# Will this change to a Trainium2 kernel pass its check?

The kernel runs 3 model parts in a row (beit, qwen317, starcoder3) on the 8 cores of one Trainium2 chip. It is written with Tile and Bass and kept as a source tree under src/, which a build step joins into one file. The check builds it, runs it in the instruction-level simulator with the race detector on, and compares the outputs with a reference. The source before the change passes.

## The change

~~~diff
--- /dev/null
+++ b/src/common/gains.py
@@ -0,0 +1,9 @@
+from src.common.types import AF, OP
+def merge(k, w, g, chunks, at):
+    nc, s = k.nc, k.s
+    for c in range(chunks):
+        b = c + chunks
+        nc.scalar.activation(w[:, b], w[:, b], AF.Copy, scale=g[:, b:b + 1]).then_inc(s.gw, 1)
+        nc.vector.wait_ge(s.gw, at + c + 1)
+        nc.vector.scalar_tensor_tensor(w[:, c], w[:, c], g[:, c:c + 1], w[:, b], op0=OP.mult, op1=OP.add).then_inc(s.gd, 1)
+
--- a/src/common/norm.py
+++ b/src/common/norm.py
@@ -60,15 +60,14 @@
 def rms_finish(k, at, x, g, d, eps, out):
     nc, s, n, q = k.nc, k.s, at.n, at.dve
     _, t, c = x.shape
-    many = out.shape[2] // c
-    xg = block(k.t.nx, t, many * c)
     across(k, n, q, t)
-    twice = x if many == 1 else x.unsqueeze(2).to_broadcast([128, t, many, c])
-    split = (lambda v: v) if many == 1 else (lambda v: v.rearrange("p t (m c) -> p t m c", m=many))
-    nc.vector.tensor_tensor(split(xg), twice, split(long(g, t)), op=OP.mult).then_inc(s.nd, 1)
+    if g is not None:
+        xg = block(k.t.nx, t, c)
+        nc.vector.tensor_tensor(xg, x, long(g, t), op=OP.mult).then_inc(s.nd, 1)
+        x, q = xg, q + 1
     rstd(k, at, n, t, d, eps)
     nc.vector.wait_ge(s.na, at.norm + 1)
-    nc.vector.wait_ge(s.nd, q + 1)
-    nc.vector.tensor_tensor(out, xg, wide(k.t.nrstd[:, :t], many * c), op=OP.mult).then_inc(s.nd, 1)
-    return at._replace(n=n + 1, norm=at.norm + 1, dve=q + 2)
+    nc.vector.wait_ge(s.nd, q)
+    nc.vector.tensor_tensor(out, x, wide(k.t.nrstd[:, :t], c), op=OP.mult).then_inc(s.nd, 1)
+    return at._replace(n=n + 1, norm=at.norm + 1, dve=q + 1)
 
--- a/src/common/sems.py
+++ b/src/common/sems.py
@@ -13,8 +13,8 @@
         bs=one("bs"), bm=one("bm"), br=one("br"), bx=one("bx"),
         sx=one("sx"), sr=one("sr"), sp=one("sp"),
         nd=one("nd"), na=one("na"),
-        ha=one("ha"), hm=one("hm"),
         rd=one("rd"), ra=one("ra"),
+        gw=one("gw"), gd=one("gd"),
         res=one("res"),
         end=many("end", 2),
         got=many("got", EXCHANGES), sent=many("sent", EXCHANGES),
--- a/src/common/types.py
+++ b/src/common/types.py
@@ -8,6 +8,4 @@
     soft: int = 0
     norm: int = 0
     dve: int = 0
-    hid: int = 0
-    xs: int = 0
 
--- a/src/qwen317/plan.py
+++ b/src/qwen317/plan.py
@@ -11,10 +11,11 @@
     *stack(arena.QWEN_W, 0, 4, ("qqkv_w", [128, 16, 512], BF), ("qo_w", [128, 2, 2048], BF)),
     *stack(arena.QWEN_W + 24_576, 0, 5, ("qgu_w", [128, 2, 16, 768], BF), ("qdown_w", [128, 6, 2048], BF)),
     *stack(A + 62_720, 0, 4, ("qcg", [128, 2, 3, 128], F32), ("qsg", [128, 2, 3, 128], F32), ("qcs", [128, 2, 2, 64], BF), ("qg", [128, 2, 128], BF)),
-    *stack(A + 42_752, 3, 5, ("qhall", [128, 256, 16], BF)),
+    *stack(A + 42_752, 3, 4, ("qz", [128, 256, 8], BF)),
+    *stack(A + 42_752, 5, 5, ("qhall", [128, 256, 16], BF)),
     *stack(A + 10_240, 4, 5, ("qgot", [128, 2, 2048], BF), ("qx", [128, 32, 16], F32)),
     *stack(A + 24_576, 4, 5, ("qpart", [128, 2, 2048], BF)),
-    *stack(A + 50_944, 3, 5, ("qhs", [128, 32, 16], BF)),
+    *stack(A + 50_944, 3, 5, ("qhs", [128, 32, 16], BF), ("qzs", [128, 32, 8], BF)),
     *stack(arena.BEIT_W, 4, 4, ("qn", [128, 2, 3, 128], F32), ("qsw", [128, 2, 3, 128], F32), ("qrot", [128, 2, 384], BF), ("qjunk", [128, 2, 3, 128], BF), ("qv", [128, 2, 3, 128], F32), ("qkt", [128, 3, 256], BF),
            ("qval", [128, 2, 128], BF), ("qp", [128, 4, 256], BF), ("qpts", [128, 2, 512], BF), ("qmix", [128, 2, 256], BF)),
     *stack(A, 5, 5, ("qact", [128, 2, 768], F32), ("qhr", [128, 2, 768], BF)),
--- a/src/qwen317/qkv.py
+++ b/src/qwen317/qkv.py
@@ -1,14 +1,13 @@
 from src.common.arena import narrow16, wide
 from src.common.evac import by_act
 from src.common.matmul import accumulate, flip
-from src.common.stream import landed
 from src.common.types import AF, OP
 def product(k, at, m, x):
     nc, s, t, w = k.nc, k.s, k.t, at.w
     nc.tensor.wait_ge(s.got[x], 16)
-    landed(k, nc.tensor, "qwq", "qwk", "qwv")
+    nc.tensor.wait_ge(s.gd, 8)
     nc.tensor.wait_ge(s.fw[w % 2], 2 * (w // 2))
-    accumulate(k, wide(k, w)[:, :512], lambda j: t.qhall[:, m * 128:m * 128 + 128, j], lambda j: t.qqkv_w[:, j, :], 16).then_inc(s.pw, 2)
+    accumulate(k, wide(k, w)[:, :512], lambda j: t.qz[:, m * 128:m * 128 + 128, j], lambda j: t.qqkv_w[:, j, :], 8).then_inc(s.pw, 2)
     nc.scalar.wait_ge(s.pw, 2 * w + 2)
     nc.scalar.copy(t.qn[:, m].rearrange("t h d -> t (h d)"), wide(k, w)[:, :384]).then_inc(s.ra, 1)
     nc.scalar.copy(t.qval[:, m, :], wide(k, w)[:, 384:512]).then_inc(s.fw[w % 2], 2)
@@ -25,7 +24,7 @@
     nc.scalar.wait_ge(s.ra, ra + 2)
     nc.scalar.activation(ms, ms, AF.Exp, scale=-0.5).then_inc(s.ra, 1)
     nc.vector.wait_ge(s.ra, ra)
-    nc.vector.wait_ge(s.cd, 13)
+    nc.vector.wait_ge(s.cd, 14)
     nc.vector.tensor_tensor(sw[:, :, :64], qk[:, :, 64:], t.qsg[:, m, :, :64], op=OP.mult)
     nc.vector.tensor_tensor(sw[:, :, 64:], qk[:, :, :64], t.qsg[:, m, :, 64:], op=OP.mult)
     nc.vector.tensor_tensor(v, qk, t.qcg[:, m], op=OP.mult).then_inc(s.rd, 1)
--- a/src/qwen317/tables.py
+++ b/src/qwen317/tables.py
@@ -2,7 +2,7 @@
 from src.qwen317.config import SCALE
 def build(k):
     nc, s, t = k.nc, k.s, k.t
-    nc.vector.tensor_copy(t.qvecf[:], t.qvec[:])
+    nc.vector.tensor_copy(t.qvecf[:], t.qvec[:]).then_inc(s.cd, 1)
     for m in range(2):
         for h in range(3):
             g = t.qg[:, h // 2]
--- a/src/qwen317/tokens.py
+++ b/src/qwen317/tokens.py
@@ -4,9 +4,9 @@
 from src.qwen317.plan import vec
 def arrive(k, at, x, y):
     nc, s, t = k.nc, k.s, k.t
-    at = norm.rms_finish(k, at, y, vec(k, "qwen317_g_a"), 1024, 0, t.qhs[:])
+    at = norm.rms_finish(k, at, y, None, 1024, 0, t.qzs[:])
     nc.gpsimd.wait_ge(s.nd, at.dve)
-    exchange.gather(k, x, spread(t.qhall[:]), t.qhs[:].rearrange("p (m t) c -> p m (t c)", t=16))
+    exchange.gather(k, x, spread(t.qz[:]), t.qzs[:].rearrange("p (m t) c -> p m (t c)", t=16))
     return at
 def keep(k, at, y):
     nc, s, t = k.nc, k.s, k.t
@@ -22,10 +22,9 @@
     nc.vector.tensor_tensor(t.qx[:, own, :], t.qx[:, own, :], sums, op=OP.add).then_inc(s.fn[n % 4], 1)
     nc.vector.wait_ge(s.fn[n % 4], n // 4 + 1)
     return norm.rms_sum(k, at._replace(n=n + 1), t.qx[:, own, :])
-def enter_finish(k, at, m, x, sent):
+def enter_finish(k, at, m, x):
     nc, s, t = k.nc, k.s, k.t
     own = slice(16 * m, 16 * m + 16)
-    nc.vector.wait_ge(s.sent[sent], 16)
     at = norm.rms_finish(k, at, t.qx[:, own, :], vec(k, "qwen317_g_m"), 2048, 0, t.qhs[:, own, :])
     nc.gpsimd.wait_ge(s.nd, at.dve)
     exchange.gather(k, x, spread(t.qhall[:])[:, m:m + 1], t.qhs[:, own, :].rearrange("p (m t) c -> p m (t c)", t=16))
--- a/src/schedule.py
+++ b/src/schedule.py
@@ -2,7 +2,9 @@
 from src.beit import attention as b_attn, mlp as b_mlp, plan as beit, qkv as b_qkv, residual as b_res
 from src.common import arena, consts, exchange, norm, sems, stream, vectors
 from src.common.evac import by_act, by_dve
+from src.common.gains import merge
 from src.common.rows import rows
+from src.common.stream import landed
 from src.common.types import At, BF, F32
 from src.common.warm import warm
 from src.qwen317 import attention as q_attn, mlp as q_mlp, plan as qwen, qkv as q_qkv, tables, tokens as q_tok
@@ -54,7 +56,7 @@
     stream.issue(k, beit.loads(k, 1))
     stream.issue(k, qwen.loads(k, 0))
     stream.issue(k, qwen.loads(k, 1, (s.got[7], 16)))
-    stream.issue(k, qwen.loads(k, 2, (s.got[12], 16)))
+    stream.issue(k, qwen.loads(k, 2))
 def section(k):
     nc, s, t = k.nc, k.s, k.t
     begin(k)
@@ -75,7 +77,6 @@
     at = b_mlp.enter_center(k, at, last)
     warm(k, at.n, 2)
     at = b_mlp.enter_finish(k, at, 3, last)
-    tables.build(k)
     at = b_mlp.enter_sum(k, at, (2,), rest)
     warm(k, at.n, 3)
     at = b_mlp.enter_center(k, at, rest)
@@ -92,6 +93,11 @@
         at = b_mlp.turn(k, at, i, made[m])
         at = b_mlp.down(k, at, m, i, n, i)
     b_mlp.send(k, 5, last, (at.w - 2, at.w - 1))
+    tables.build(k)
+    for eng in (nc.scalar, nc.vector):
+        eng.wait_ge(s.cd, 13)
+        landed(k, eng, "qwq", "qwk", "qwv")
+    merge(k, t.qqkv_w, qwen.vec(k, "qwen317_g_a"), 8, 0)
     for m in (0, 1):
         made[m] = at.n
         at = b_mlp.up(k, at, m, 4)
@@ -145,13 +151,13 @@
         warm(k, at.n, 3)
         at = q_tok.enter_sum(k, at, m, 9 + m)
         warm(k, at.n, 2)
-        at = q_tok.enter_finish(k, at, m, 11 + m, 7)
+        at = q_tok.enter_finish(k, at, m, 11 + m)
     at = rows(k, at, t.by[:], t.brows[:], by_done, (by_act, by_act))
     y0_ends = (at.n - 2, at.n - 1)
     warm(k, at.n, 4)
     nc.gpsimd.wait_ge(s.got[12], 16)
     publish(k, 8, k.y[0], t.brows[:], y0_ends)
-    stream.issue(k, star.loads(k, 0, (beit_done, attention_done)))
+    stream.issue(k, star.loads(k, 0, (beit_done, attention_done, (s.got[12], 16))))
     made = []
     for m in range(2):
         at = q_mlp.up(k, at, m, 11 + m)
~~~

## Review

The diff moves the tables.build call in src/schedule.py, adds merge, and changes the gate of the third qwen group. The first question is what order schedule.py gives to loads and engine work around these places.

~~~text
$ cat -n src/schedule.py | sed -n '1,80p'
1	from types import SimpleNamespace
2	from src.beit import attention as b_attn, mlp as b_mlp, plan as beit, qkv as b_qkv, residual as b_res
3	from src.common import arena, consts, exchange, norm, sems, stream, vectors
4	from src.common.evac import by_act, by_dve
5	from src.common.rows import rows
6	from src.common.types import At, BF, F32
7	from src.common.warm import warm
8	from src.qwen317 import attention as q_attn, mlp as q_mlp, plan as qwen, qkv as q_qkv, tables, tokens as q_tok
9	from src.starcoder3 import mlp as s_mlp, plan as star, tokens as s_tok
10	def run(tc, ins, outs):
11	    nc = tc.nc
12	    base = -(-nc.sbuf_base // 32) * 32
13	    with nc.sbuf_tensor("arena", [128, arena.SBUF // 2], BF), nc.psum_tensor("psum", [128, 4096], F32) as psum:
14	        t = arena.place(nc, base, consts.ROWS + beit.ROWS + qwen.ROWS + star.ROWS)
15	        k = SimpleNamespace(tc=tc, nc=nc, ins=ins, outs=outs, s=sems.take(tc), t=t, psum=psum, load={}, dmas=0)
16	        k.y = [nc.dram_tensor(f"y{i}", list(outs[i].shape), BF) for i in range(2)]
17	        tensors = lambda names: [getattr(t, n)[:] for n in names] + [psum[:, :]]
18	        done = {(k.s.end[0], 3): tensors(n for n in vars(t) if n not in star.LATE)}
19	        done |= {(k.s.got[x], 16): [y[:, :]] for x, y in zip((8, 17), k.y)}
20	        with tc.tile_critical(name="first", done=done):
21	            at = section(k)
22	            finish(k, 0, (nc.tensor, nc.scalar, nc.vector))
23	        for out, y in zip(outs, k.y):
24	            nc.sync.dma_start(out[:, :], y[:, :])
25	        done = {(k.s.end[1], 4): tensors(n for n in star.USED if n[:4] != "sout")}
26	        done |= {(k.s.got[24 + i], 16): [getattr(t, f"sout{i}")[:]] for i in range(6)}
27	        with tc.tile_critical(name="last", done=done):
28	            star_mlp(k, at)
29	            finish(k, 1, (nc.tensor, nc.scalar, nc.vector, nc.gpsimd))
30	        for m in range(2):
31	            for i in range(3):
32	                nc.sync.dma_start(outs[2][128 * m:128 * m + 128, 1024 * i:1024 * i + 1024], getattr(t, f"sout{3 * m + i}")[:])
33	def finish(k, i, engines):
34	    for eng in engines:
35	        eng.drain().then_inc(k.s.end[i], 1)
36	def begin(k):
37	    nc, s, t = k.nc, k.s, k.t
38	    stream.issue(k, beit.loads(k, 0))
39	    vectors.load(k, nc.scalar, s.vec, t.bvec, [f"beit_{n}" for n in beit.VECTORS[:2]])
40	    for i, n in enumerate("qkv"):
41	        nc.scalar.dma_start(t.bbias[:, i * 128:i * 128 + 128], k.ins[f"beit_b_{n}"][:].unsqueeze(0)).then_inc(s.vec, 16)
42	    norm.table(k)
43	    consts.build(k)
44	    nc.tensor.wait_ge(s.cp, 2)
45	    nc.tensor.wait_ge(s.cd, 6)
46	    warm(k, 0, 20)
47	    vectors.load(k, nc.gpsimd, s.vec2, t.bvec[:, 16:], [f"beit_{n}" for n in beit.VECTORS[2:]])
48	    nc.gpsimd.dma_start(t.brow[:], k.ins["beit_b_up"][:].unsqueeze(0)).then_inc(s.vec2, 16)
49	    vectors.load(k, nc.gpsimd, s.vec2, t.qvec, qwen.VECTORS)
50	    qwen.small(k, nc.gpsimd)
51	    for row, n in ((t.srow, "up"), (t.sbias, "down")):
52	        nc.gpsimd.dma_start(row[:], k.ins[f"starcoder3_b_{n}"][:].unsqueeze(0)).then_inc(s.vec2, 16)
53	    k.pid = nc.sync.partition_id()
54	    stream.issue(k, beit.loads(k, 1))
55	    stream.issue(k, qwen.loads(k, 0))
56	    stream.issue(k, qwen.loads(k, 1, (s.got[7], 16)))
57	    stream.issue(k, qwen.loads(k, 2, (s.got[12], 16)))
58	def section(k):
59	    nc, s, t = k.nc, k.s, k.t
60	    begin(k)
61	    at, turned = b_qkv.run(k, At())
62	    b_qkv.vectors(k)
63	    at = b_res.start(k, at)
64	    nc.gpsimd.wait_ge(s.pn, at.n)
65	    exchange.grant(k, 0)
66	    nc.gpsimd.wait_ge(s.credit[0], 16)
67	    b_attn.ready(k, turned)
68	    at = b_attn.run(k, at, (3, 4, 0, 1, 2), {3: (0, (3,)), 4: (1, (4,)), 2: (2, (0, 1, 2))})
69	    return beit_mlp(k, at)
70	def beit_mlp(k, at):
71	    nc, s, t = k.nc, k.s, k.t
72	    last, rest, made = (3, 4), (0, 1, 2), {}
73	    at = b_mlp.enter_sum(k, at, (0, 1), last)
74	    warm(k, at.n, 2)
75	    at = b_mlp.enter_center(k, at, last)
76	    warm(k, at.n, 2)
77	    at = b_mlp.enter_finish(k, at, 3, last)
78	    tables.build(k)
79	    at = b_mlp.enter_sum(k, at, (2,), rest)
80	    warm(k, at.n, 3)
~~~

Lines 54-57 queue the loads in order, the third qwen group gated on got[12]; tables.build stood at line 78. From the lines of schedule.py that follow: where do beit_done, attention_done, arrive and the exchanges 6 to 12 stand relative to the merge point?

~~~text
$ cat -n src/schedule.py | sed -n '81,160p'
81	    at = b_mlp.enter_center(k, at, rest)
82	    nc.tensor.wait_ge(s.vec2, b_qkv.VEC2)
83	    made[3] = at.n
84	    at = b_mlp.up(k, at, 3, 3)
85	    at = b_mlp.enter_finish(k, at, 4, rest)
86	    b_mlp.activate(k, 0, made[3])
87	    made[4] = at.n
88	    at = b_mlp.up(k, at, 4, 3)
89	    b_mlp.activate(k, 1, made[4])
90	    for i, m in enumerate(last):
91	        n = at.n
92	        at = b_mlp.turn(k, at, i, made[m])
93	        at = b_mlp.down(k, at, m, i, n, i)
94	    b_mlp.send(k, 5, last, (at.w - 2, at.w - 1))
95	    for m in (0, 1):
96	        made[m] = at.n
97	        at = b_mlp.up(k, at, m, 4)
98	        b_mlp.activate(k, 2 + m, made[m])
99	    y = t.by[:, 48:, :]
100	    norm.table(k)
101	    at = b_mlp.leave(k, at, 5, last)
102	    at = norm.rms_sum(k, at, y)
103	    n = at.n
104	    at = b_mlp.turn(k, at, 2, made[0])
105	    at = b_mlp.down(k, at, 0, 2, n, 2)
106	    at = q_tok.arrive(k, at, 7, y)
107	    made[2] = at.n
108	    at = b_mlp.up(k, at, 2, 4)
109	    b_mlp.activate(k, 4, made[2])
110	    for i, m in ((3, 1), (4, 2)):
111	        n = at.n
112	        at = b_mlp.turn(k, at, i, made[m])
113	        at = b_mlp.down(k, at, m, i, n, 2)
114	    b_mlp.send(k, 6, rest, range(at.w - 3, at.w))
115	    exchange.grant(k, 1)
116	    warm(k, at.n, 8)
117	    return qwen_layer(k, at, y, (s.pw, 2 * at.w))
118	def publish(k, x, y, out, ends):
119	    for n in ends:
120	        k.nc.gpsimd.wait_ge(k.s.fn[n % 4], n // 4 + 1)
121	    exchange.gather_rows(k, x, y[:, :].rearrange("(m r p) f -> m r p f", p=16, r=8), out)
122	def qwen_layer(k, at, y, beit_done):
123	    nc, s, t = k.nc, k.s, k.t
124	    u = at.soft
125	    norm.table(k)
126	    for m in range(2):
127	        at = q_qkv.product(k, at, m, 7)
128	        at = q_qkv.rotate(k, at, m)
129	    nc.gpsimd.wait_ge(s.credit[1], 16)
130	    for m in range(2):
131	        n = at.n
132	        at = q_qkv.turn(k, at, m)
133	        at = q_attn.score(k, at, m, n)
134	    for m in range(2):
135	        at = q_attn.mix(k, at, m, u + 2 * m)
136	        if m == 0:
137	            for eng in (nc.scalar, nc.vector):
138	                eng.wait_ge(s.sent[6], 16)
139	        at = q_attn.project(k, at, m, at.n - 1, 9 + m)
140	    attention_done = (s.pw, 2 * at.w)
141	    at = q_tok.keep(k, at, y)
142	    at = b_mlp.leave(k, at, 6, (0, 1, 2))
143	    by_done = (s.nd, at.dve)
144	    for m in range(2):
145	        warm(k, at.n, 3)
146	        at = q_tok.enter_sum(k, at, m, 9 + m)
147	        warm(k, at.n, 2)
148	        at = q_tok.enter_finish(k, at, m, 11 + m, 7)
149	    at = rows(k, at, t.by[:], t.brows[:], by_done, (by_act, by_act))
150	    y0_ends = (at.n - 2, at.n - 1)
151	    warm(k, at.n, 4)
152	    nc.gpsimd.wait_ge(s.got[12], 16)
153	    publish(k, 8, k.y[0], t.brows[:], y0_ends)
154	    stream.issue(k, star.loads(k, 0, (beit_done, attention_done)))
155	    made = []
156	    for m in range(2):
157	        at = q_mlp.up(k, at, m, 11 + m)
158	        made.append(at.w - 1)
159	    stream.issue(k, star.loads(k, 1, ((s.pw, 2 * at.w),)))
160	    nc.sync.wait_ge(s.got[16], 16)
~~~

The diff also edits src/qwen317/plan.py, where qz, qzs and qhall are placed. Which bytes and phases do the qwen tiles take, and which loads form groups 0, 1 and 2, including the one that lost its got[12] gate?

~~~text
$ cat -n src/qwen317/plan.py | sed -n '1,60p'
1	from src.common import arena
2	from src.common.arena import stack
3	from src.common.stream import by_features, by_rows
4	from src.common.types import BF, F32
5	VECTORS = ("qwen317_g_a", "qwen317_g_m", "starcoder3_g_m", "starcoder3_b_m")
6	STARTS = (0, 16, 32, 56, 80)
7	A = arena.ACTS
8	ROWS = [
9	    *stack(4_096, 0, 9, ("qvec", [128, 80], BF), ("qvecf", [128, 80], F32), ("qms", [128, 2, 3], F32), ("qy", [128, 32, 16], BF)),
10	    *stack(A + 62_720, 5, 9, ("qrows", [32, 2048], BF)),
11	    *stack(arena.QWEN_W, 0, 4, ("qqkv_w", [128, 16, 512], BF), ("qo_w", [128, 2, 2048], BF)),
12	    *stack(arena.QWEN_W + 24_576, 0, 5, ("qgu_w", [128, 2, 16, 768], BF), ("qdown_w", [128, 6, 2048], BF)),
13	    *stack(A + 62_720, 0, 4, ("qcg", [128, 2, 3, 128], F32), ("qsg", [128, 2, 3, 128], F32), ("qcs", [128, 2, 2, 64], BF), ("qg", [128, 2, 128], BF)),
14	    *stack(A + 42_752, 3, 5, ("qhall", [128, 256, 16], BF)),
15	    *stack(A + 10_240, 4, 5, ("qgot", [128, 2, 2048], BF), ("qx", [128, 32, 16], F32)),
16	    *stack(A + 24_576, 4, 5, ("qpart", [128, 2, 2048], BF)),
17	    *stack(A + 50_944, 3, 5, ("qhs", [128, 32, 16], BF)),
18	    *stack(arena.BEIT_W, 4, 4, ("qn", [128, 2, 3, 128], F32), ("qsw", [128, 2, 3, 128], F32), ("qrot", [128, 2, 384], BF), ("qjunk", [128, 2, 3, 128], BF), ("qv", [128, 2, 3, 128], F32), ("qkt", [128, 3, 256], BF),
19	           ("qval", [128, 2, 128], BF), ("qp", [128, 4, 256], BF), ("qpts", [128, 2, 512], BF), ("qmix", [128, 2, 256], BF)),
20	    *stack(A, 5, 5, ("qact", [128, 2, 768], F32), ("qhr", [128, 2, 768], BF)),
21	    *stack(A + 20_480, 5, 5, ("qhidt", [128, 2, 768], BF)),
22	]
23	def loads(k, part, gate=None):
24	    ins, t = k.ins, k.t
25	    if part == 0:
26	        for n, a, b in (("q", 0, 256), ("k", 256, 384), ("v", 384, 512)):
27	            w = ins[f"qwen317_w_{n}"].rearrange("(h p j) n -> h p j n", p=128, j=8)
28	            yield f"qw{n}", [(t.qqkv_w[:, 8 * h:8 * h + 8, a:b], w[h]) for h in range(2)], gate
29	        yield "qo_w", by_rows(t.qo_w, ins["qwen317_w_o"], 1024), gate
30	    if part < 2:
31	        n = ("gate", "up")[part]
32	        yield f"qw{n}", [d for h in range(2) for d in by_features(t.qgu_w[:, part, 8 * h:8 * h + 8, :], ins[f"qwen317_w_{n}"], h)], gate
33	    else:
34	        yield "qdown", by_rows(t.qdown_w, ins["qwen317_w_down"], 1024), gate
35	def small(k, eng):
36	    ins, t, sem = k.ins, k.t, k.s.vec2
37	    for i, n in enumerate(("cos", "sin")):
38	        eng.dma_start(t.qcs[:, i], ins[f"qwen317_{n}"].rearrange("(m t) d -> t m d", t=128)).then_inc(sem, 16)
39	    for i, n in enumerate(("g_qn", "g_kn")):
40	        eng.dma_start(t.qg[:, i], ins[f"qwen317_{n}"][:].unsqueeze(0).to_broadcast([128, 128])).then_inc(sem, 16)
41	def vec(k, name):
42	    i = VECTORS.index(name)
43	    return k.t.qvecf[:, STARTS[i]:STARTS[i + 1]]
~~~

plan.py lines 14, 17 and 34 place qhall and qhs and gate qdown; qvecf, qcg and qsg sit at lines 9 and 13. Which tiles of the qwen317 and starcoder3 plans share bytes with qzs, qz, qdown, qcg and qvecf, and in which phases?

~~~text
$ grep -rnE 'stack\(|^ +\(\"|^[A-Z_, ]+ = |def (stack|place)' src
src/main.py:2:ALL = ("core_a", "core_b", "hbm")
src/starcoder3/config.py:1:TILES = 2
src/starcoder3/config.py:2:WIDTH, HIDDEN, CHUNKS = 3072, 768, 24
src/starcoder3/config.py:3:EPS = 1
src/starcoder3/plan.py:5:A, Q = arena.ACTS, arena.QWEN_W
src/starcoder3/plan.py:6:ROWS = [
src/starcoder3/plan.py:7:    *stack(14_848, 0, 9, ("srow", [1, 768], BF)),
src/starcoder3/plan.py:8:    *stack(6_144, 0, 9, ("sbias", [1, 3072], BF)),
src/starcoder3/plan.py:9:    *stack(arena.BEIT_W, 5, 7, ("sup0_w", [128, 16, 768], BF)),
src/starcoder3/plan.py:10:    *stack(Q, 5, 7, ("sup1_w", [128, 8, 768], BF), ("sdown0_w", [128, 2, 3072], BF)),
src/starcoder3/plan.py:11:    *stack(Q + 24_576, 6, 7, ("shall", [128, 256, 24], BF), ("sdown1_w", [128, 4, 3072], BF), ("sgot", [128, 2, 3072], BF)),
src/starcoder3/plan.py:12:    *stack(A + 33_280, 6, 7, ("sx", [128, 32, 24], F32), ("shs", [128, 32, 24], BF), ("shr", [128, 2, 768], BF)),
src/starcoder3/plan.py:13:    *stack(A, 7, 7, ("spart", [128, 2, 3072], BF), ("shidt", [128, 2, 768], BF)),
src/starcoder3/plan.py:14:    *stack(A + 18_432, 7, 7, ("srows", [16, 6, 1024], BF)),
src/starcoder3/plan.py:15:    *stack(A + 42_752, 7, 7, *((f"sout{i}", [128, 1024], BF) for i in range(6))),
src/starcoder3/plan.py:17:LATE = ("sgot", "spart", "shidt", "srows", "shr", *(f"sout{i}" for i in range(6)))
src/starcoder3/plan.py:18:USED = (*LATE, "srow", "sbias", "shall", "sup0_w", "sup1_w", "sdown0_w", "sdown1_w", "ident", "sel", "one", "qrows")
src/qwen317/config.py:1:TILES = 2
src/qwen317/config.py:2:HEADS, DIM = 2, 128
src/qwen317/config.py:3:WIDTH, HIDDEN = 2048, 768
src/qwen317/config.py:4:SCALE = 0.088388348
src/qwen317/config.py:5:EPS = 0
src/qwen317/plan.py:5:VECTORS = ("qwen317_g_a", "qwen317_g_m", "starcoder3_g_m", "starcoder3_b_m")
src/qwen317/plan.py:6:STARTS = (0, 16, 32, 56, 80)
src/qwen317/plan.py:7:A = arena.ACTS
src/qwen317/plan.py:8:ROWS = [
src/qwen317/plan.py:9:    *stack(4_096, 0, 9, ("qvec", [128, 80], BF), ("qvecf", [128, 80], F32), ("qms", [128, 2, 3], F32), ("qy", [128, 32, 16], BF)),
src/qwen317/plan.py:10:    *stack(A + 62_720, 5, 9, ("qrows", [32, 2048], BF)),
src/qwen317/plan.py:11:    *stack(arena.QWEN_W, 0, 4, ("qqkv_w", [128, 16, 512], BF), ("qo_w", [128, 2, 2048], BF)),
src/qwen317/plan.py:12:    *stack(arena.QWEN_W + 24_576, 0, 5, ("qgu_w", [128, 2, 16, 768], BF), ("qdown_w", [128, 6, 2048], BF)),
src/qwen317/plan.py:13:    *stack(A + 62_720, 0, 4, ("qcg", [128, 2, 3, 128], F32), ("qsg", [128, 2, 3, 128], F32), ("qcs", [128, 2, 2, 64], BF), ("qg", [128, 2, 128], BF)),
src/qwen317/plan.py:14:    *stack(A + 42_752, 3, 5, ("qhall", [128, 256, 16], BF)),
src/qwen317/plan.py:15:    *stack(A + 10_240, 4, 5, ("qgot", [128, 2, 2048], BF), ("qx", [128, 32, 16], F32)),
src/qwen317/plan.py:16:    *stack(A + 24_576, 4, 5, ("qpart", [128, 2, 2048], BF)),
src/qwen317/plan.py:17:    *stack(A + 50_944, 3, 5, ("qhs", [128, 32, 16], BF)),
src/qwen317/plan.py:18:    *stack(arena.BEIT_W, 4, 4, ("qn", [128, 2, 3, 128], F32), ("qsw", [128, 2, 3, 128], F32), ("qrot", [128, 2, 384], BF), ("qjunk", [128, 2, 3, 128], BF), ("qv", [128, 2, 3, 128], F32), ("qkt", [128, 3, 256], BF),
src/qwen317/plan.py:19:           ("qval", [128, 2, 128], BF), ("qp", [128, 4, 256], BF), ("qpts", [128, 2, 512], BF), ("qmix", [128, 2, 256], BF)),
src/qwen317/plan.py:20:    *stack(A, 5, 5, ("qact", [128, 2, 768], F32), ("qhr", [128, 2, 768], BF)),
src/qwen317/plan.py:21:    *stack(A + 20_480, 5, 5, ("qhidt", [128, 2, 768], BF)),
src/common/arena.py:3:SBUF = 212_640
(82 lines in all)
~~~

The diff moves tables.build, whose increments on cd the new waits of 13 and 14 count, and drops a wait on sent[7]. Where in src do s.cd, s.vec2, s.sent and qvec appear?

~~~text
$ grep -rnE 's\.cd|sent\[|vec2|VEC2|qvec|s\.gw|s\.gd|s\.h[am]\b|\.hid|\.xs\b|qhs|qhall|qcs|rms_finish|landed\(' src
src/starcoder3/mlp.py:11:    landed(k, nc.tensor, "sup")
src/starcoder3/mlp.py:27:    landed(k, nc.tensor, "sdown0", "sdown1")
src/qwen317/tokens.py:7:    at = norm.rms_finish(k, at, y, vec(k, "qwen317_g_a"), 1024, 0, t.qhs[:])
src/qwen317/tokens.py:9:    exchange.gather(k, x, spread(t.qhall[:]), t.qhs[:].rearrange("p (m t) c -> p m (t c)", t=16))
src/qwen317/tokens.py:28:    nc.vector.wait_ge(s.sent[sent], 16)
src/qwen317/tokens.py:29:    at = norm.rms_finish(k, at, t.qx[:, own, :], vec(k, "qwen317_g_m"), 2048, 0, t.qhs[:, own, :])
src/qwen317/tokens.py:31:    exchange.gather(k, x, spread(t.qhall[:])[:, m:m + 1], t.qhs[:, own, :].rearrange("p (m t) c -> p m (t c)", t=16))
src/qwen317/tables.py:5:    nc.vector.tensor_copy(t.qvecf[:], t.qvec[:])
src/qwen317/tables.py:12:                nc.vector.scalar_tensor_tensor(t.qcg[:, m, h, here], t.qcs[:, 0, m], scale, g[:, here], op0=OP.mult, op1=OP.mult)
src/qwen317/tables.py:13:                last = nc.vector.scalar_tensor_tensor(t.qsg[:, m, h, here], t.qcs[:, 1, m], sign, g[:, there], op0=OP.mult, op1=OP.mult)
src/qwen317/tables.py:14:    last.then_inc(s.cd, 1)
src/qwen317/mlp.py:11:        landed(k, nc.tensor, f"qw{name}")
src/qwen317/mlp.py:15:            accumulate(k, bank, lambda j: t.qhall[:, m * 128:m * 128 + 128, j], lambda j: t.qgu_w[:, i, j, cols], 16).then_inc(s.pw, 1)
src/qwen317/mlp.py:29:    landed(k, nc.tensor, "qdown")
src/qwen317/mlp.py:31:    nc.scalar.wait_ge(s.sent[sent], 16)
src/qwen317/mlp.py:32:    nc.vector.wait_ge(s.sent[sent], 16)
src/qwen317/plan.py:9:    *stack(4_096, 0, 9, ("qvec", [128, 80], BF), ("qvecf", [128, 80], F32), ("qms", [128, 2, 3], F32), ("qy", [128, 32, 16], BF)),
src/qwen317/plan.py:13:    *stack(A + 62_720, 0, 4, ("qcg", [128, 2, 3, 128], F32), ("qsg", [128, 2, 3, 128], F32), ("qcs", [128, 2, 2, 64], BF), ("qg", [128, 2, 128], BF)),
src/qwen317/plan.py:14:    *stack(A + 42_752, 3, 5, ("qhall", [128, 256, 16], BF)),
src/qwen317/plan.py:17:    *stack(A + 50_944, 3, 5, ("qhs", [128, 32, 16], BF)),
src/qwen317/plan.py:36:    ins, t, sem = k.ins, k.t, k.s.vec2
src/qwen317/plan.py:38:        eng.dma_start(t.qcs[:, i], ins[f"qwen317_{n}"].rearrange("(m t) d -> t m d", t=128)).then_inc(sem, 16)
src/qwen317/plan.py:43:    return k.t.qvecf[:, STARTS[i]:STARTS[i + 1]]
src/qwen317/attention.py:44:    landed(k, nc.tensor, "qo_w")
src/qwen317/qkv.py:9:    landed(k, nc.tensor, "qwq", "qwk", "qwv")
src/qwen317/qkv.py:11:    accumulate(k, wide(k, w)[:, :512], lambda j: t.qhall[:, m * 128:m * 128 + 128, j], lambda j: t.qqkv_w[:, j, :], 16).then_inc(s.pw, 2)
src/qwen317/qkv.py:28:    nc.vector.wait_ge(s.cd, 13)
src/schedule.py:45:    nc.tensor.wait_ge(s.cd, 6)
src/schedule.py:47:    vectors.load(k, nc.gpsimd, s.vec2, t.bvec[:, 16:], [f"beit_{n}" for n in beit.VECTORS[2:]])
src/schedule.py:48:    nc.gpsimd.dma_start(t.brow[:], k.ins["beit_b_up"][:].unsqueeze(0)).then_inc(s.vec2, 16)
src/schedule.py:49:    vectors.load(k, nc.gpsimd, s.vec2, t.qvec, qwen.VECTORS)
src/schedule.py:52:        nc.gpsimd.dma_start(row[:], k.ins[f"starcoder3_b_{n}"][:].unsqueeze(0)).then_inc(s.vec2, 16)
src/schedule.py:82:    nc.tensor.wait_ge(s.vec2, b_qkv.VEC2)
src/schedule.py:138:                eng.wait_ge(s.sent[6], 16)
src/schedule.py:184:            eng.wait_ge(k.s.sent[x], 16)
src/schedule.py:195:        k.nc.gpsimd.wait_ge(k.s.sent[x], 16)
src/schedule.py:197:        k.nc.gpsimd.wait_ge(k.s.credit_sent[c], 16)
src/common/norm.py:60:def rms_finish(k, at, x, g, d, eps, out):
src/common/stream.py:14:def landed(k, eng, *names):
src/common/consts.py:21:    nc.vector.memset(t.zeros[:], 0.0).then_inc(s.cd, 1)
(70 lines in all)
~~~

The moved call is tables.build, at line 78 of schedule.py. Which engines run it, what does it wait on, and how many increments does it make on cd?

~~~text
$ cat -n src/qwen317/tables.py | sed -n '1,30p'
1	from src.common.types import OP
2	from src.qwen317.config import SCALE
3	def build(k):
4	    nc, s, t = k.nc, k.s, k.t
5	    nc.vector.tensor_copy(t.qvecf[:], t.qvec[:])
6	    for m in range(2):
7	        for h in range(3):
8	            g = t.qg[:, h // 2]
9	            scale = SCALE if h < 2 else 1.0
10	            for a, sign in ((0, -scale), (64, scale)):
11	                here, there = slice(a, a + 64), slice(64 - a, 128 - a)
12	                nc.vector.scalar_tensor_tensor(t.qcg[:, m, h, here], t.qcs[:, 0, m], scale, g[:, here], op0=OP.mult, op1=OP.mult)
13	                last = nc.vector.scalar_tensor_tensor(t.qsg[:, m, h, here], t.qcs[:, 1, m], sign, g[:, there], op0=OP.mult, op1=OP.mult)
14	    last.then_inc(s.cd, 1)
~~~

qkv.py in the diff waits on cd and got, and the merge point calls landed. What does stream.py do for issue and landed, which semaphore and count does each load carry, and which engine waits at a gate?

~~~text
$ cat -n src/common/stream.py | sed -n '1,60p'
1	from src.common.sems import LOADS
2	def issue(k, loads):
3	    nc, ring = k.nc, k.s.ld
4	    for name, dmas, gate in loads:
5	        if gate is not None:
6	            nc.sync.wait_ge(*gate)
7	        for dst, src in dmas:
8	            i = k.dmas
9	            if i >= LOADS:
10	                nc.sync.wait_ge(ring[i % LOADS], 16 * (i // LOADS))
11	            nc.sync.dma_start(dst, src).then_inc(ring[i % LOADS], 16)
12	            k.dmas = i + 1
13	        k.load[name] = (k.dmas - min(len(dmas), LOADS), k.dmas)
14	def landed(k, eng, *names):
15	    for name in names:
16	        for i in range(*k.load[name]):
17	            eng.wait_ge(k.s.ld[i % LOADS], 16 * (i // LOADS + 1))
18	def by_features(dst, w, h):
19	    rows = w.rearrange("(h p j) n -> h j p n", p=128, j=8)
20	    return [(dst[:, j, :], rows[h, j]) for j in range(8)]
21	def by_rows(dst, w, cols):
22	    rows = w.rearrange("(c p) n -> c p n", p=128)
23	    return [(dst[:, c, a:a + cols], rows[c, :, a:a + cols]) for c in range(rows.shape[0]) for a in range(0, w.shape[1], cols)]
~~~

tables.py line 14 makes one cd increment, made two by the diff; stream.py lines 4-12 put every gate on sync. The placement and cd lists were cut short. Which beit tiles lie beside A+51,968, and where else is cd raised or awaited?

~~~text
$ grep -rnE '^ROWS|\*stack\((BEIT|A|arena|Q|B|[0-9]|W|ACTS)[^)]*, [0-9], [0-4], |^(SBUF|ACTS|BEIT_W|QWEN_W|A|B|LOADS|VEC2|EXCHANGES)\b|\.cd\b|s\.got\[7\]' src
src/starcoder3/plan.py:5:A, Q = arena.ACTS, arena.QWEN_W
src/starcoder3/plan.py:6:ROWS = [
src/qwen317/tables.py:14:    last.then_inc(s.cd, 1)
src/qwen317/plan.py:7:A = arena.ACTS
src/qwen317/plan.py:8:ROWS = [
src/qwen317/plan.py:11:    *stack(arena.QWEN_W, 0, 4, ("qqkv_w", [128, 16, 512], BF), ("qo_w", [128, 2, 2048], BF)),
src/qwen317/plan.py:13:    *stack(A + 62_720, 0, 4, ("qcg", [128, 2, 3, 128], F32), ("qsg", [128, 2, 3, 128], F32), ("qcs", [128, 2, 2, 64], BF), ("qg", [128, 2, 128], BF)),
src/qwen317/plan.py:18:    *stack(arena.BEIT_W, 4, 4, ("qn", [128, 2, 3, 128], F32), ("qsw", [128, 2, 3, 128], F32), ("qrot", [128, 2, 384], BF), ("qjunk", [128, 2, 3, 128], BF), ("qv", [128, 2, 3, 128], F32), ("qkt", [128, 3, 256], BF),
src/qwen317/qkv.py:28:    nc.vector.wait_ge(s.cd, 13)
src/schedule.py:45:    nc.tensor.wait_ge(s.cd, 6)
src/schedule.py:56:    stream.issue(k, qwen.loads(k, 1, (s.got[7], 16)))
src/common/arena.py:3:SBUF = 212_640
src/common/consts.py:3:ROWS = stack(
src/common/consts.py:21:    nc.vector.memset(t.zeros[:], 0.0).then_inc(s.cd, 1)
src/common/consts.py:22:    nc.vector.memset(t.ones[:], 1.0).then_inc(s.cd, 1)
src/common/consts.py:23:    nc.vector.memset(t.one[:], 1.0).then_inc(s.cd, 1)
src/common/consts.py:24:    nc.vector.memset(t.eps[:, 0:1], 1e-6).then_inc(s.cd, 1)
src/common/consts.py:25:    nc.vector.memset(t.eps[:, 1:2], 1e-5).then_inc(s.cd, 1)
src/common/consts.py:28:        nc.vector.tensor_reduce(t.sel[:], t.ident[:].rearrange("k (r p) -> k p r", p=16), axis=AX.X, op=OP.add).then_inc(s.cd, 1)
src/common/sems.py:2:LOADS = 10
src/common/sems.py:3:EXCHANGES = 44
src/beit/plan.py:7:ROWS = [
src/beit/plan.py:11:    *stack(arena.BEIT_W, 0, 3, ("bqkv_w", [128, 3, 8, 128], BF), ("bo_w", [128, 1024], BF), ("bup_w", [128, 8, 512], BF), ("bdown_w", [128, 4, 1024], BF)),
src/beit/plan.py:12:    *stack(arena.ACTS, 0, 0, ("bx", [128, 5, 1024], BF), ("bh0", [128, 8, 640], BF), ("bxn", [128, 2, 1024], BF)),
src/beit/plan.py:13:    *stack(arena.ACTS, 1, 4, ("bgot", [128, 5, 1024], BF)),
src/beit/plan.py:14:    *stack(arena.ACTS + 10_240, 1, 3, ("bhall", [128, 640, 8], BF)),
src/beit/plan.py:15:    *stack(arena.ACTS + 20_480, 1, 1, ("bpts", [128, 2, 640], BF), ("bmix", [128, 128], BF)),
src/beit/plan.py:16:    *stack(arena.ACTS + 24_576, 0, 3, ("bpart", [128, 5, 1024], BF)),
src/beit/plan.py:17:    *stack(arena.ACTS + 34_816, 0, 4, ("bxt", [128, 80, 8], F32), ("bhs", [128, 80, 8], BF)),
src/beit/plan.py:18:    *stack(arena.ACTS + 38_656, 0, 1, ("bqkv", [128, 5, 384], BF), ("bqkt", [128, 3, 640], BF), ("bpos", [128, 2, 1152], BF), ("bp", [128, 2, 2, 640], BF)),
src/beit/plan.py:19:    *stack(arena.ACTS + 38_656, 2, 3, ("bhr", [128, 2, 512], BF), ("bhidt", [128, 2, 512], BF)),
src/beit/plan.py:20:    *stack(arena.ACTS + 56_064, 0, 0, ("bxr", [80, 1024], BF), ("bbias", [1, 384], BF)),
src/beit/plan.py:21:    *stack(12_288, 0, 0, ("bbiasf", [128, 384], F32)),
src/beit/plan.py:23:    *stack(16_384, 3, 4, ("by", [128, 80, 8], BF)),
src/beit/plan.py:24:    *stack(arena.ACTS + 60_160, 3, 4, ("brows", [80, 1024], BF)),
src/beit/ln.py:13:    nc.scalar.wait_ge(s.cd, 6)
src/beit/qkv.py:16:    nc.vector.tensor_copy(t.bvecf[:, :16], t.bvec[:, :16]).then_inc(s.cd, 1)
src/beit/qkv.py:38:    nc.vector.tensor_copy(t.bvecf[:, 16:], t.bvec[:, 16:]).then_inc(s.cd, 1)
src/beit/qkv.py:39:    nc.vector.wait_ge(s.cd, 10)
src/beit/qkv.py:40:    nc.vector.tensor_tensor(t.lsbo[:], vec(k, "ls_a"), vec(k, "b_o"), op=OP.mult).then_inc(s.cd, 1)
(45 lines in all)
~~~

In the diff star.loads gets a third gate. How does the star and beit code use the gates and the vec2 and vec waits?

~~~text
$ grep -rnE 'gates?\b|\bVEC2?\b|s\.vec2?\b|def grant|def load\(|def build|credit\[' src
src/main.py:10:        "qwen317_w_gate": cols, "qwen317_w_up": cols, "qwen317_w_down": rows,
src/starcoder3/plan.py:19:def loads(k, part, gates):
src/starcoder3/plan.py:21:    for gate in gates:
src/starcoder3/plan.py:22:        k.nc.sync.wait_ge(*gate)
src/qwen317/tables.py:3:def build(k):
src/qwen317/mlp.py:9:    for i, name in enumerate(("gate", "up")):
src/qwen317/plan.py:23:def loads(k, part, gate=None):
src/qwen317/plan.py:28:            yield f"qw{n}", [(t.qqkv_w[:, 8 * h:8 * h + 8, a:b], w[h]) for h in range(2)], gate
src/qwen317/plan.py:29:        yield "qo_w", by_rows(t.qo_w, ins["qwen317_w_o"], 1024), gate
src/qwen317/plan.py:31:        n = ("gate", "up")[part]
src/qwen317/plan.py:32:        yield f"qw{n}", [d for h in range(2) for d in by_features(t.qgu_w[:, part, 8 * h:8 * h + 8, :], ins[f"qwen317_w_{n}"], h)], gate
src/qwen317/plan.py:34:        yield "qdown", by_rows(t.qdown_w, ins["qwen317_w_down"], 1024), gate
src/qwen317/plan.py:36:    ins, t, sem = k.ins, k.t, k.s.vec2
src/schedule.py:39:    vectors.load(k, nc.scalar, s.vec, t.bvec, [f"beit_{n}" for n in beit.VECTORS[:2]])
src/schedule.py:41:        nc.scalar.dma_start(t.bbias[:, i * 128:i * 128 + 128], k.ins[f"beit_b_{n}"][:].unsqueeze(0)).then_inc(s.vec, 16)
src/schedule.py:47:    vectors.load(k, nc.gpsimd, s.vec2, t.bvec[:, 16:], [f"beit_{n}" for n in beit.VECTORS[2:]])
src/schedule.py:48:    nc.gpsimd.dma_start(t.brow[:], k.ins["beit_b_up"][:].unsqueeze(0)).then_inc(s.vec2, 16)
src/schedule.py:49:    vectors.load(k, nc.gpsimd, s.vec2, t.qvec, qwen.VECTORS)
src/schedule.py:52:        nc.gpsimd.dma_start(row[:], k.ins[f"starcoder3_b_{n}"][:].unsqueeze(0)).then_inc(s.vec2, 16)
src/schedule.py:66:    nc.gpsimd.wait_ge(s.credit[0], 16)
src/schedule.py:82:    nc.tensor.wait_ge(s.vec2, b_qkv.VEC2)
src/schedule.py:129:    nc.gpsimd.wait_ge(s.credit[1], 16)
src/common/stream.py:4:    for name, dmas, gate in loads:
src/common/stream.py:5:        if gate is not None:
src/common/stream.py:6:            nc.sync.wait_ge(*gate)
src/common/consts.py:7:def build(k):
src/common/vectors.py:1:def load(k, eng, sem, dst, names):
src/common/exchange.py:13:def grant(k, c):
src/common/exchange.py:14:    return k.nc.gpsimd.remote_sem_update_broadcast(remote_sem=k.s.credit[c], local_sem=k.s.credit_sent[c])
src/common/softmax.py:8:    nc.vector.tensor_reduce(mx, scores, axis=AX.X, op=OP.max, negate=True).then_inc(s.sx, 1)
src/beit/qkv.py:9:VEC, VEC2 = 16 * 5, 16 * 17
src/beit/qkv.py:15:    nc.vector.wait_ge(s.vec, VEC)
src/beit/qkv.py:37:    nc.vector.wait_ge(s.vec2, VEC2)
src/beit/qkv.py:44:    nc.tensor.wait_ge(s.vec, VEC)
src/build.py:158:def load(name):
~~~

star/plan.py lines 21-22 wait on every gate, so got[12] is kept for star loads; bp at A+50,944 is limited to phases 0-1. The cd list was cut. What completes it, do ha, hm, hid or xs survive, which sent waits exist, and is AF.Copy with a tile scale used?

~~~text
$ grep -rnE 's\.h[am]\b|\bhid=|\.hid\b|\bxs=|\.xs\b|sent\[|for x in|s\.cd\b|def spread|AF\.Copy|[^_]scale=[a-z]' src
src/qwen317/tokens.py:28:    nc.vector.wait_ge(s.sent[sent], 16)
src/qwen317/tokens.py:42:def spread(hall):
src/qwen317/tables.py:14:    last.then_inc(s.cd, 1)
src/qwen317/mlp.py:31:    nc.scalar.wait_ge(s.sent[sent], 16)
src/qwen317/mlp.py:32:    nc.vector.wait_ge(s.sent[sent], 16)
src/qwen317/qkv.py:28:    nc.vector.wait_ge(s.cd, 13)
src/schedule.py:45:    nc.tensor.wait_ge(s.cd, 6)
src/schedule.py:138:                eng.wait_ge(s.sent[6], 16)
src/schedule.py:183:        for x in (13, 14):
src/schedule.py:184:            eng.wait_ge(k.s.sent[x], 16)
src/schedule.py:194:    for x in range(30):
src/schedule.py:195:        k.nc.gpsimd.wait_ge(k.s.sent[x], 16)
src/schedule.py:197:        k.nc.gpsimd.wait_ge(k.s.credit_sent[c], 16)
src/common/consts.py:21:    nc.vector.memset(t.zeros[:], 0.0).then_inc(s.cd, 1)
src/common/consts.py:22:    nc.vector.memset(t.ones[:], 1.0).then_inc(s.cd, 1)
src/common/consts.py:23:    nc.vector.memset(t.one[:], 1.0).then_inc(s.cd, 1)
src/common/consts.py:24:    nc.vector.memset(t.eps[:, 0:1], 1e-6).then_inc(s.cd, 1)
src/common/consts.py:25:    nc.vector.memset(t.eps[:, 1:2], 1e-5).then_inc(s.cd, 1)
src/common/consts.py:28:        nc.vector.tensor_reduce(t.sel[:], t.ident[:].rearrange("k (r p) -> k p r", p=16), axis=AX.X, op=OP.add).then_inc(s.cd, 1)
src/common/exchange.py:3:        out, in_, remote_sem=k.s.got[x], local_sem=k.s.sent[x], rearrange="R (S p) m f -> S (R p) m f", sizes={"p": 16})
src/common/exchange.py:6:        out, in_, remote_sem=k.s.got[x], local_sem=k.s.sent[x], repeat="R p m f -> S p m R f")
src/common/exchange.py:9:        out, in_, remote_sem=k.s.got[x], local_sem=k.s.sent[x], repeat="R (m p) f -> S m R p f", sizes={"p": 16})
src/common/exchange.py:12:        out, in_, remote_sem=k.s.got[x], local_sem=k.s.sent[x], repeat="R p f -> S (R p) f")
src/common/exchange.py:14:    return k.nc.gpsimd.remote_sem_update_broadcast(remote_sem=k.s.credit[c], local_sem=k.s.credit_sent[c])
src/beit/mlp.py:13:    for x in x_in:
src/beit/mlp.py:52:        (nc.scalar if h else nc.vector).wait_ge(s.sent[sent], 16)
src/beit/ln.py:13:    nc.scalar.wait_ge(s.cd, 6)
src/beit/qkv.py:16:    nc.vector.tensor_copy(t.bvecf[:, :16], t.bvec[:, :16]).then_inc(s.cd, 1)
src/beit/qkv.py:24:            done = sum(x[0] in "BTQF" for x in ORDER[:ORDER.index(g)])
src/beit/qkv.py:38:    nc.vector.tensor_copy(t.bvecf[:, 16:], t.bvec[:, 16:]).then_inc(s.cd, 1)
src/beit/qkv.py:39:    nc.vector.wait_ge(s.cd, 10)
src/beit/qkv.py:40:    nc.vector.tensor_tensor(t.lsbo[:], vec(k, "ls_a"), vec(k, "b_o"), op=OP.mult).then_inc(s.cd, 1)
src/beit/qkv.py:41:    nc.vector.tensor_tensor(t.lsbd[:], vec(k, "ls_m"), vec(k, "b_down"), op=OP.mult).then_inc(s.cd, 1)
src/beit/qkv.py:54:        eng.wait_ge(s.cd, 7)
src/beit/qkv.py:57:            last = nc.vector.tensor_scalar(w, w, g, None, op0=OP.mult) if eng is nc.vector else nc.scalar.activation(w, w, AF.Copy, scale=g)
src/beit/qkv.py:58:        last.then_inc(s.cd, 1)
src/beit/qkv.py:63:    nc.tensor.wait_ge(s.cd, 9)
src/beit/qkv.py:76:        nc.scalar.activation(t.bqkt[rows, e, m * 128:m * 128 + 128], narrow16(k, n)[rows, :128], AF.Copy, scale=SCALE)
src/beit/residual.py:17:        nc.vector.wait_ge(s.cd, 11)
src/build.py:33:            todo += [x for x in ast.walk(n) if isinstance(x, ast.NamedExpr)]
(55 lines in all)
~~~

The diff rewrites rms_finish in src/common/norm.py, which arrive and enter_finish call. How do rms_sum, across and rstd use nx, nrstd and the nd, na and fn counts, and does the path without gains keep an order for every read?

~~~text
$ cat -n src/common/norm.py | sed -n '1,75p'
1	from src.common.arena import narrow
2	from src.common.types import AF, AX, OP
3	from src.common.vectors import long, wide
4	def table(k):
5	    k.nc.scalar.preload_act_table_set("natural_log_exp_and_others")
6	def block(tile, t, c):
7	    return tile[:, :t * c].rearrange("p (t c) -> p t c", c=c)
8	def across(k, n, step, t):
9	    nc, s = k.nc, k.s
10	    nc.tensor.wait_ge(s.fn[n % 4], n // 4)
11	    nc.tensor.wait_ge(s.nd, step)
12	    nc.tensor.matmul(narrow(k, n)[:, :t], k.t.ones[:], k.t.nsum[:, :t], start=True, stop=True).then_inc(s.pn, 1)
13	def rstd(k, at, n, t, d, eps):
14	    nc, s = k.nc, k.s
15	    r = k.t.nrstd[:, :t]
16	    nc.scalar.wait_ge(s.pn, n + 1)
17	    nc.scalar.activation(r, narrow(k, n)[:, :t], AF.Ln, bias=k.t.eps[:, eps:eps + 1], scale=1.0 / d).then_inc(s.fn[n % 4], 1)
18	    nc.scalar.wait_ge(s.fn[n % 4], n // 4 + 1)
19	    nc.scalar.activation(r, r, AF.Exp, scale=-0.5).then_inc(s.na, 1)
20	def ln_sum(k, at, x):
21	    nc, s = k.nc, k.s
22	    nc.vector.wait_ge(s.nd, at.dve)
23	    nc.vector.tensor_reduce(k.t.nsum[:, :x.shape[1]], x, axis=AX.X, op=OP.add).then_inc(s.nd, 1)
24	    return at._replace(dve=at.dve + 1)
25	def ln_center(k, at, x, d):
26	    nc, s, n, q = k.nc, k.s, at.n, at.dve
27	    _, t, c = x.shape
28	    cent, sq = block(k.t.nx, t, c), block(k.t.nsq, t, c)
29	    across(k, n, q, t)
30	    nc.vector.wait_ge(s.pn, n + 1)
31	    nc.vector.scalar_tensor_tensor(cent, wide(narrow(k, n)[:, :t], c), -1.0 / d, x, op0=OP.mult, op1=OP.add).then_inc(s.fn[n % 4], 1)
32	    nc.vector.wait_ge(s.fn[n % 4], n // 4 + 1)
33	    nc.vector.tensor_tensor(sq, cent, cent, op=OP.mult).then_inc(s.nd, 1)
34	    nc.vector.wait_ge(s.nd, q + 1)
35	    nc.vector.tensor_reduce(k.t.nsum[:, :t], sq, axis=AX.X, op=OP.add).then_inc(s.nd, 1)
36	    return at._replace(n=n + 1, dve=q + 2)
37	def ln_finish(k, at, g, b, d, eps, out):
38	    nc, s, n, q = k.nc, k.s, at.n, at.dve
39	    _, t, c = out.shape
40	    cent, sq = block(k.t.nx, t, c), block(k.t.nsq, t, c)
41	    across(k, n, q, t)
42	    nc.vector.wait_ge(s.nd, q)
43	    nc.vector.tensor_tensor(sq, cent, long(g, t), op=OP.mult).then_inc(s.nd, 1)
44	    rstd(k, at, n, t, d, eps)
45	    nc.vector.wait_ge(s.na, at.norm + 1)
46	    nc.vector.wait_ge(s.nd, q + 1)
47	    nc.vector.tensor_tensor(sq, sq, wide(k.t.nrstd[:, :t], c), op=OP.mult).then_inc(s.nd, 1)
48	    nc.vector.wait_ge(s.nd, q + 2)
49	    nc.vector.tensor_tensor(out, sq, long(b, t), op=OP.add).then_inc(s.nd, 1)
50	    return at._replace(n=n + 1, norm=at.norm + 1, dve=q + 3)
51	def rms_sum(k, at, x):
52	    nc, s, q = k.nc, k.s, at.dve
53	    _, t, c = x.shape
54	    sq = block(k.t.nsq, t, c)
55	    nc.vector.wait_ge(s.nd, q)
56	    nc.vector.tensor_tensor(sq, x, x, op=OP.mult).then_inc(s.nd, 1)
57	    nc.vector.wait_ge(s.nd, q + 1)
58	    nc.vector.tensor_reduce(k.t.nsum[:, :t], sq, axis=AX.X, op=OP.add).then_inc(s.nd, 1)
59	    return at._replace(dve=q + 2)
60	def rms_finish(k, at, x, g, d, eps, out):
61	    nc, s, n, q = k.nc, k.s, at.n, at.dve
62	    _, t, c = x.shape
63	    many = out.shape[2] // c
64	    xg = block(k.t.nx, t, many * c)
65	    across(k, n, q, t)
66	    twice = x if many == 1 else x.unsqueeze(2).to_broadcast([128, t, many, c])
67	    split = (lambda v: v) if many == 1 else (lambda v: v.rearrange("p t (m c) -> p t m c", m=many))
68	    nc.vector.tensor_tensor(split(xg), twice, split(long(g, t)), op=OP.mult).then_inc(s.nd, 1)
69	    rstd(k, at, n, t, d, eps)
70	    nc.vector.wait_ge(s.na, at.norm + 1)
71	    nc.vector.wait_ge(s.nd, q + 1)
72	    nc.vector.tensor_tensor(out, xg, wide(k.t.nrstd[:, :t], many * c), op=OP.mult).then_inc(s.nd, 1)
73	    return at._replace(n=n + 1, norm=at.norm + 1, dve=q + 2)
~~~

cd reaches 12 before tables.build: six in consts.py, one at beit/qkv.py 16, two at 58, three at 38-41; ha, hm, hid, xs have no listed reader, and a scaled Copy stands at 57. What do spread and the got waits require, and what orders late writers of sout over qzs?

~~~text
$ grep -rnE 'hall\.|range\(30\)|sout|s\.got\[|s\.pw, 2 \* at|gather\(|assert|^[A-Z_]+(, [A-Z_]+)+ =|^(ACTS|QWEN_W|BEIT_W)|grant\(|def spread|credit_sent' src
src/starcoder3/tokens.py:22:    exchange.gather(k, x, spread(t.shall[:])[:, m:m + 1], t.shs[:, own, :].rearrange("p (m t) c -> p m (t c)", t=16))
src/starcoder3/tokens.py:29:            nc.tensor.wait_ge(s.got[x_in], 16)
src/starcoder3/tokens.py:43:    exchange.gather_tokens(k, x_out, getattr(t, f"sout{3 * m + i}")[:], t.srows[:, 3 * m + i, :])
src/starcoder3/config.py:2:WIDTH, HIDDEN, CHUNKS = 3072, 768, 24
src/starcoder3/mlp.py:10:    nc.tensor.wait_ge(s.got[x], 16)
src/starcoder3/plan.py:5:A, Q = arena.ACTS, arena.QWEN_W
src/starcoder3/plan.py:15:    *stack(A + 42_752, 7, 7, *((f"sout{i}", [128, 1024], BF) for i in range(6))),
src/starcoder3/plan.py:17:LATE = ("sgot", "spart", "shidt", "srows", "shr", *(f"sout{i}" for i in range(6)))
src/qwen317/tokens.py:9:    exchange.gather(k, x, spread(t.qhall[:]), t.qhs[:].rearrange("p (m t) c -> p m (t c)", t=16))
src/qwen317/tokens.py:18:    nc.tensor.wait_ge(s.got[x], 16)
src/qwen317/tokens.py:31:    exchange.gather(k, x, spread(t.qhall[:])[:, m:m + 1], t.qhs[:, own, :].rearrange("p (m t) c -> p m (t c)", t=16))
src/qwen317/tokens.py:36:    nc.tensor.wait_ge(s.got[x_in], 16)
src/qwen317/tokens.py:42:def spread(hall):
src/qwen317/tokens.py:43:    return hall.rearrange("p (m r t) c -> p m r (t c)", r=8, t=16)
src/qwen317/config.py:2:HEADS, DIM = 2, 128
src/qwen317/config.py:3:WIDTH, HIDDEN = 2048, 768
src/qwen317/mlp.py:8:    nc.tensor.wait_ge(s.got[x], 16)
src/qwen317/qkv.py:8:    nc.tensor.wait_ge(s.got[x], 16)
src/schedule.py:19:        done |= {(k.s.got[x], 16): [y[:, :]] for x, y in zip((8, 17), k.y)}
src/schedule.py:25:        done = {(k.s.end[1], 4): tensors(n for n in star.USED if n[:4] != "sout")}
src/schedule.py:26:        done |= {(k.s.got[24 + i], 16): [getattr(t, f"sout{i}")[:]] for i in range(6)}
src/schedule.py:32:                nc.sync.dma_start(outs[2][128 * m:128 * m + 128, 1024 * i:1024 * i + 1024], getattr(t, f"sout{3 * m + i}")[:])
src/schedule.py:56:    stream.issue(k, qwen.loads(k, 1, (s.got[7], 16)))
src/schedule.py:57:    stream.issue(k, qwen.loads(k, 2, (s.got[12], 16)))
src/schedule.py:65:    exchange.grant(k, 0)
src/schedule.py:115:    exchange.grant(k, 1)
src/schedule.py:117:    return qwen_layer(k, at, y, (s.pw, 2 * at.w))
src/schedule.py:140:    attention_done = (s.pw, 2 * at.w)
src/schedule.py:152:    nc.gpsimd.wait_ge(s.got[12], 16)
src/schedule.py:159:    stream.issue(k, star.loads(k, 1, ((s.pw, 2 * at.w),)))
src/schedule.py:160:    nc.sync.wait_ge(s.got[16], 16)
src/schedule.py:175:    nc.gpsimd.wait_ge(s.got[16], 16)
src/schedule.py:194:    for x in range(30):
src/schedule.py:197:        k.nc.gpsimd.wait_ge(k.s.credit_sent[c], 16)
src/common/arena.py:4:FIXED, BEIT_W, ACTS, QWEN_W = 0, 18_432, 43_008, 113_664
src/common/arena.py:16:        assert at + size <= SBUF, (name, at + size)
src/common/arena.py:18:            assert name != other and (at + size <= at2 or at2 + size2 <= at or dies < born2 or dies2 < born), (name, other)
src/common/exchange.py:3:        out, in_, remote_sem=k.s.got[x], local_sem=k.s.sent[x], rearrange="R (S p) m f -> S (R p) m f", sizes={"p": 16})
src/common/exchange.py:4:def gather(k, x, out, in_):
src/common/exchange.py:6:        out, in_, remote_sem=k.s.got[x], local_sem=k.s.sent[x], repeat="R p m f -> S p m R f")
(53 lines in all)
~~~

arena.py line 4 and its assertion at line 18, with spread at tokens.py 42-43, show valid 8-chunk placements; the printed lines did not show what orders sout writers directly against the qzs read, so that stays open. Does the check agree that the counts, bytes and orders of the changed kernel hold?

## Verdict

1. The change folds g_a into qqkv_w: merge combines chunks c and c+8, and arrive sends eight unscaled chunks. So the product is algebraically equal.
2. cd: consts.py 21-28 gives 6, beit/qkv.py 16 one, 58 two, 38-41 three, total 12. qvecf makes 13, the last table 14. Scalar and vector wait for 13 before merge, rotate for 14. Vector waits for 10 at line 39, so the scalar increment at 58 precedes 13.
3. Tensor formerly waited for landed loads. Now both merge engines wait for them and tensor waits for gd 8, raised by vector, itself behind gw.
4. rms_finish without gains makes one nd increment and returns q+1; rms_sum line 55 already ordered y.
5. qz ends at A+46,848; qzs spans A+51,968 to A+52,480, apart from qhs, so dropping sent[7] exposes no qhs read. bp there ends in phase 1. qhall arrives by exchanges 11 and 12, likely after got[9] and project, which follow both products.
6. qdown ends at 113,664+98,304=211,968, under 212,640; no star tile takes its bytes, as those from QWEN_W + 24,576 end at 187,392, where qdown_w starts. star/plan.py 21-22 waits for every gate, so got[12] still comes before the loads of star.loads(k, 0).
7. Open: the order of sout4 writes after the qzs read. Removed fields had no printed reader. The cd list weighs most and holds.

Forecast: passes.

## The check

~~~text
tile_stack_beit_qwen317_starcoder3.py: 33 modules, 1236 lines
Relative error of output 0 in the simulator: 3.371e-03
Relative error of output 1 in the simulator: 4.900e-03
Relative error of output 2 in the simulator: 5.469e-03
1 passed
~~~

## What the pass rests on

The check passed with errors of 3.371e-03, 4.900e-03 and 5.469e-03. The cd total of 12 before tables.build makes 13 mean that the copy into qvecf is complete. What does the check report when both engines accept 12 before merge?

In src/schedule.py the loop before merge makes scalar and vector wait for cd 13. Six increments in consts.py, one at beit/qkv.py line 16, two at line 58 and three at lines 38 to 41 make 12, and the vector copy into qvecf makes 13. With a wait for 12, nothing read orders the scalar engine's read of the gains in merge after that copy. The race detector should name the vector write of qvecf and the scalar read.

~~~diff
--- a/src/schedule.py
+++ b/src/schedule.py
@@ -95,7 +95,7 @@
     b_mlp.send(k, 5, last, (at.w - 2, at.w - 1))
     tables.build(k)
     for eng in (nc.scalar, nc.vector):
-        eng.wait_ge(s.cd, 13)
+        eng.wait_ge(s.cd, 12)
         landed(k, eng, "qwq", "qwk", "qwv")
     merge(k, t.qqkv_w, qwen.vec(k, "qwen317_g_a"), 8, 0)
     for m in (0, 1):
~~~

Likely a data race: RaceCondition on qvecf between the vector copy in tables.build and the scalar activation in merge, with no deadlock and no build refusal.

~~~text
tile_stack_beit_qwen317_starcoder3.py: 33 modules, 1236 lines
E   concourse.bass_interp.WorkerRaceCondition: Worker process crashed during simulation: 1 (exit code 1), 2 (exit code 1), 3 (exit code 1), 4 (exit code 1), 5 (exit code 1), 6 (exit code 1), 7 (exit code 1), 8 (exit code 1)
E   Worker 1 raised bass_rust.RaceCondition: Single-core race (core 0)
E   READ(timed_kernel/qvecf_142) without proper synchronization with prior op WRITE(timed_kernel/qvecf_142) which is DVE instruction #105, but this READ is only synchronized with DVE instructions through #103.
E   Prior Instruction I-1347 : DVE TensorCopy out=[dt.float32@timed_kernel/qvecf_142_set:[[80, 128], [1, 80]]] in=[dt.bfloat16@timed_kernel/qvec_141_set:[[80, 128], [1, 80]]]  update:S[cd]++1 layer=timed_kernel
E   Current Instruction I-1386 : ACT Activation wait:S[ld3]>=64 out=[dt.bfloat16@timed_kernel/qqkv_w_146_set+4096:[[8192, 128], [1, 512]]] in=[dt.bfloat16@timed_kernel/qqkv_w_146_set+4096:[[8192, 128], [1, 512]], 0, dt.float32@timed_kernel/qvecf_142_set+8:[[80, 128], [1, 1]], 0] func=ActivationFunctionType.Copy  update:S[gw]++1 layer=timed_kernel
E   Prior WRITE AP: PhysicalAccessPattern(ap=[[80, 128], [1, 80]], offset=0, dtype=dt.float32, dynamic_ap_info=None, memref='timed_kernel/qvecf_142', memsetref='timed_kernel/qvecf_142_set', shape_register=None, bass_ap=None)
E   Current READ AP: PhysicalAccessPattern(ap=[[80, 128], [1, 1]], offset=8, dtype=dt.float32, dynamic_ap_info=None, memref='timed_kernel/qvecf_142', memsetref='timed_kernel/qvecf_142_set', shape_register=None, bass_ap=None)
E   Shadow view of prior WRITE:671
E   Shadow view of current READ:696
E   Prior Instruction Traceback:
E     File "test_sim_stack_beit_qwen317_starcoder3.py", line 1161, in test_tile_stack_beit_qwen317_starcoder3
E       _rtest()
E     File "test_sim_stack_beit_qwen317_starcoder3.py", line 867, in test_tile_stack_beit_qwen317_starcoder3
E       _ret = tile_stack_beit_qwen317_starcoder3_kernel(tc, ins, outs)
E     File "src/main.py:14, in tile_stack_beit_qwen317_starcoder3_kernel
E       schedule__run(tc, ins, outs)
E     File "src/schedule.py:23, in schedule__run
E       at = schedule__section(k)
E     File "src/schedule.py:71, in schedule__section
E       return schedule__beit_mlp(k, at)
E     File "src/schedule.py:96, in schedule__beit_mlp
E       qwen317_tables__build(k)
E     File "src/qwen317/tables.py:5, in qwen317_tables__build
E       nc.vector.tensor_copy(t.qvecf[:], t.qvec[:]).then_inc(s.cd, 1)
E   Current Instruction Traceback:
E     File "test_sim_stack_beit_qwen317_starcoder3.py", line 1161, in test_tile_stack_beit_qwen317_starcoder3
E       _rtest()
E     File "test_sim_stack_beit_qwen317_starcoder3.py", line 867, in test_tile_stack_beit_qwen317_starcoder3
E       _ret = tile_stack_beit_qwen317_starcoder3_kernel(tc, ins, outs)
E     File "src/main.py:14, in tile_stack_beit_qwen317_starcoder3_kernel
E       schedule__run(tc, ins, outs)
E     File "src/schedule.py:23, in schedule__run
E       at = schedule__section(k)
E     File "src/schedule.py:71, in schedule__section
E       return schedule__beit_mlp(k, at)
E     File "src/schedule.py:100, in schedule__beit_mlp
E       common_gains__merge(k, t.qqkv_w, qwen317_plan__vec(k, "qwen317_g_a"), 8, 0)
E     File "src/common/gains.py:6, in common_gains__merge
E       nc.scalar.activation(w[:, b], w[:, b], common_types__AF.Copy, scale=g[:, b:b + 1]).then_inc(s.gw, 1)
E   caused by RuntimeError: in instruction I-1386: OpDebugInfo(OpDebugInfoData { op_name: None, tensorizer_id: None, filename: Some("tile_stack_beit_qwen317_starcoder3.py"), lineno: Some(27), bass_funcname: Some("common_gains__merge"), kernel_name: Some("test_tile_stack_beit_qwen317_starcoder3:timed_kernel"), 
E   (The other workers' errors are in this exception's `raised`, and on stderr.)
1 failed
~~~

## Why

In src/qwen317/tables.py the vector copy into qvecf now increments cd. Twelve increments precede it, so it makes 13. In src/schedule.py scalar and vector wait for cd 13 before merge in src/common/gains.py, where scalar reads qvecf as its scale. The changed kernel passed. With the wait lowered to 12, worker 1 raised RaceCondition: scalar's read of qvecf was synchronized with vector instructions only through #103, while the copy was #105. That patch lowered both engines' waits, so the runs do not isolate vector's. Nor do they isolate the dropped sent[7] wait, the moved got[12] gate or the separate qz and qzs tiles. Here, scalar's read of a vector-written gain tile held where the awaited cd count included the copy's own increment, and raced where it stopped one short.

Read before the verdict: src/schedule.py:1-80, src/schedule.py:81-160, src/qwen317/plan.py:1-60, src/qwen317/tables.py:1-30, src/common/stream.py:1-60, src/common/norm.py:1-75.
